# Will this change to a Trainium2 kernel pass its check?

The kernel runs 3 model parts in a row (vith, minicpm2, bitnet) on the 8 cores of one Trainium2 chip. It is written with Tile and Bass and kept as a source tree under src/, which a build step joins into one file. The check builds it, runs it in the instruction-level simulator with the race detector on, and compares the outputs with a reference. The source before the change passes.

## The change

~~~diff
--- a/src/bitnet/norm.py
+++ b/src/bitnet/norm.py
@@ -18,6 +18,6 @@
     hT = k.kept["b.h1T"] = k.sbuf("b.h1T", [128, KT, BATCH])
     yield from rows.turned_norm(k, ("b.ss", "b.hn"), x[:BATCH, :], k.packed["bitnet_g_a"], hT)
     xres = k.kept["b.xres"] = k.sbuf("b.xres", [128, QC])
-    pid = nc.sync.partition_id()
-    nc.sync.dma_start(out=xres[:BATCH, :], in_=x[:BATCH, bass.ds(pid * QC, QC)])
+    pid = nc.scalar.partition_id()
+    nc.scalar.dma_start(out=xres[:BATCH, :], in_=x[:BATCH, bass.ds(pid * QC, QC)])
 
--- a/src/common/down.py
+++ b/src/common/down.py
@@ -1,21 +1,18 @@
 from src.common import transpose
 from src.common.kit import ALU
-from src.common.layer import SHARE, WIDE
 from src.common.weave import Wait
 from src.common.weave_cost import BIG, LANDED, pe
 CHUNKS = ((0, 512), (512, 1024), (1024, 1536))
 def scatter_shares(k, c, g, hid, w):
-    got = k.kept[f"{c.tag}.got{g.tag}"] = k.traffic.receive(g.tag, [[128, 8, SHARE]] * g.n)
+    got = k.kept[f"{c.tag}.got{g.tag}"] = k.traffic.receive(g.tag, [[128, 8, c.e]] * g.n)
     for n, i in enumerate(g.tiles):
-        part = k.sbuf(f"{c.tag}.part{i}", [128, WIDE])
+        part = k.sbuf(f"{c.tag}.part{i}", [128, c.d])
         for b, (lo, hi) in enumerate(CHUNKS):
             hi = min(hi, c.d)
             ps = k.bank(g, [128, hi - lo])
             for m in range(c.tiles):
                 k.nc.tensor.matmul(ps[:], hid[: c.rows, m, 128 * n : 128 * n + 128], w[: c.rows, m, lo:hi], start=m == 0, stop=m == c.tiles - 1)
             transpose.copy(k, "act" if b == 1 else "dve", part[:, lo:hi], ps[:])
-            if b == 0 and c.d < WIDE:
-                transpose.copy(k, "dve", part[:, c.d :], part[:, : WIDE - c.d])
             yield pe(c.tiles, hi - lo)
         x = k.traffic.piece([got[n]])
         x.scatter(got[n][:], part[:], "R (S u) (o f) -> S (o u) R f", o=8)
@@ -23,13 +20,13 @@
     yield Wait(LANDED if g.n == 1 else BIG)
 def sum_shares(k, c, g, x1):
     nc, got = k.nc, k.kept[f"{c.tag}.got{g.tag}"]
-    y = k.kept[f"{c.tag}.y{g.tag}"] = k.sbuf(f"{c.tag}.y{g.tag}", [128, g.n, SHARE])
+    y = k.kept[f"{c.tag}.y{g.tag}"] = k.sbuf(f"{c.tag}.y{g.tag}", [128, g.n, c.e])
     for t in range(g.n):
-        ps = k.bank(g, [128, SHARE])
+        ps = k.bank(g, [128, c.e])
         for r in range(8):
             nc.tensor.matmul(ps[:], k.ident[:], got[t][:, r, :], start=r == 0, stop=r == 7)
         nc.vector.scalar_tensor_tensor(out=y[:, t, :], in0=ps[:], scalar=c.branch, in1=x1[:, t, :], op0=ALU.mult, op1=ALU.add)
-        yield pe(8, SHARE)
+        yield pe(8, c.e)
 def deliver(k, c, g, out):
     whole = k.traffic.whole[c.tag]
     y, lo = k.kept[f"{c.tag}.y{g.tag}"], 128 * g.first
@@ -38,6 +35,6 @@
     for t in range(g.n):
         x.gather(rows[128 * t : 128 * t + 128, :], y[:, t, :], "R (o u) f -> S (R u) (o f)", o=8)
     x.arrive()
-    k.nc.sync.dma_start(out=out[lo : lo + g.tokens, :], in_=rows[:, : c.d])
+    k.nc.sync.dma_start(out=out[lo : lo + g.tokens, :], in_=rows)
     yield 0.0
 
--- a/src/common/exchange.py
+++ b/src/common/exchange.py
@@ -3,7 +3,7 @@
 SEMAPHORES = 30
 SLOTS = {"f": (7680, 6144), "b": (9216, 9216)}
 HELD = {"x": 5120}
-WHOLE = {"v": (512, 1536), "m": (512, 1536)}
+WHOLE = {"v": (512, 1280), "m": (512, 1536)}
 _BYTES = {**{f"{c}{n}": size for c, sizes in SLOTS.items() for n, size in enumerate(sizes)}, **HELD}
 REGIONS = [(f"x.{name}", size, ("end",)) for name, size in _BYTES.items()]
 class Traffic:
--- a/src/common/layer.py
+++ b/src/common/layer.py
@@ -1,6 +1,4 @@
 from dataclasses import dataclass
-WIDE = 1536
-SHARE = WIDE // 8
 @dataclass(frozen=True)
 class Prompt:
     tag: str
--- /dev/null
+++ b/src/common/widen.py
@@ -0,0 +1,34 @@
+from src.common.kit import ALU
+def pieces(narrow, wide):
+    e, w, f, out = narrow // 8, wide // 8, 0, []
+    while f < wide:
+        (to, at), (from_, col) = divmod(f, w), divmod(f % narrow, e)
+        n = min(w - at, e - col)
+        out.append((to, at, from_, col, n))
+        f += n
+    return out
+def groups(narrow, wide):
+    found = {}
+    for to, at, from_, col, n in pieces(narrow, wide):
+        found.setdefault((at, col, n), []).append((to, from_))
+    e, w = narrow // 8, wide // 8
+    cover = [(0, 0, e), (e, 0, w - e)]
+    order = [g for g in cover if g in found] + sorted(g for g in found if g not in cover)
+    assert order[:2] == cover
+    return [(*g, found[g]) for g in order]
+def prepare(k, region, narrow, wide):
+    table = groups(narrow, wide)
+    t = k.sbuf(region, [128, len(table), 128])
+    k.nc.gpsimd.memset(t[:], 0.0)
+    for g, (_, _, _, moves) in enumerate(table):
+        for to, from_ in moves:
+            d = t[:, g, 16 * to : 16 * to + 16]
+            k.nc.gpsimd.affine_select(out=d, in_=d, pattern=[[-1, 16]], compare_op=ALU.not_equal, fill=1.0, base=-16 * from_, channel_multiplier=1)
+    return t, table
+def widen(k, g, moved, rows, out):
+    t, table = moved
+    ps = k.bank(g, [128, out.shape[-1]])
+    for n, (at, col, count, _) in enumerate(table):
+        k.nc.tensor.matmul(ps[:, at : at + count], t[:, n, :], rows[:, col : col + count], start=n < 2, stop=n >= len(table) - 2, skip_group_check=True)
+    k.nc.scalar.copy(out=out, in_=ps[:])
+
--- a/src/minicpm2/enter.py
+++ b/src/minicpm2/enter.py
@@ -1,12 +1,16 @@
-from src.common import down, norms, owner
+from src.common import down, norms, owner, widen
 from src.common.weave import Wait
 from src.common.weave_cost import OUT
 from src.minicpm2.config import CFG, D
 from src.vith.config import CFG as VITH
 def run(k, g):
     owner.blank_mix(k, CFG, g)
-    yield from down.sum_shares(k, VITH, g, k.kept[f"v.x1e{g.tag}"])
+    yield from down.sum_shares(k, VITH, g, k.kept[f"v.x1d{g.tag}"])
+    x = k.kept[f"m.x{g.tag}"] = k.sbuf(f"m.x{g.tag}", [128, g.n, CFG.e])
+    for t in range(g.n):
+        widen.widen(k, g, k.kept["widen"], k.kept[f"v.y{g.tag}"][:, t, :], x[:, t, :])
+        yield 0.6
     yield Wait(OUT)
-    h = yield from norms.own_rms(k, CFG, g, "m.n1", k.kept[f"v.y{g.tag}"], k.own["minicpm2_g_a"], D)
+    h = yield from norms.own_rms(k, CFG, g, "m.n1", x, k.own["minicpm2_g_a"], D)
     owner.gather_turned(k, CFG, g, "h1", h)
 
--- a/src/minicpm2/mid.py
+++ b/src/minicpm2/mid.py
@@ -6,7 +6,7 @@
     yield from k.stream.need("m.wo")
     yield Wait(LANDED)
     mz = owner.turned_mix(k, CFG, g)
-    yield from owner.output_product(k, CFG, g, mz, k.kept["m.wo"], k.kept[f"v.y{g.tag}"])
+    yield from owner.output_product(k, CFG, g, mz, k.kept["m.wo"], k.kept[f"m.x{g.tag}"])
     x1 = k.kept[f"m.x1{g.tag}"]
     yield Wait(OUT)
     h = yield from norms.own_rms(k, CFG, g, "m.n2", x1, k.own["minicpm2_g_m"], D)
--- a/src/minicpm2/plan.py
+++ b/src/minicpm2/plan.py
@@ -1,5 +1,4 @@
 from src.common.group import BULK, FAST
-from src.common.layer import SHARE, WIDE
 from src.minicpm2.config import COLS, D, KT, MINE, MT, WIDTH
 E = D // 8
 BOTH = lambda s: (f"{s}.f", f"{s}.b")
@@ -7,7 +6,7 @@
     t, n = g.tag, g.n
     enter, qkv, att, mid, mlp = ((f"m.{s}.{t}",) for s in ("in", "qkv", "att", "mid", "mlp"))
     return [
-        (f"m.n1s{t}", 2 * n * 4, enter), (f"m.n1j{t}", E * 4, enter), (f"m.n1h{t}", n * E * 2, enter),
+        (f"m.x{t}", n * E * 2, mid), (f"m.n1s{t}", 2 * n * 4, enter), (f"m.n1j{t}", E * 4, enter), (f"m.n1h{t}", n * E * 2, enter),
         (f"m.h1T{t}", KT * n * 32, qkv), (f"m.h1g{t}", 8 * KT * n * 32, qkv),
         *[(f"m.{s}{j}{t}", n * b, qkv) for s, b in (("raw", 256), ("ra", 512), ("rb", 512)) for j in range(2)], (f"m.vT{t}", n * 256, qkv),
         (f"m.negmax{t}", n * MINE * 2, att), (f"m.rs{t}", MINE * 4, att), *[(f"m.p{j}{t}", 4 * MINE * 256, att) for j in range(2)],
@@ -16,8 +15,8 @@
         (f"m.n2s{t}", 2 * n * 4, mid), (f"m.n2j{t}", E * 4, mid), (f"m.n2h{t}", n * E * 2, mid),
         (f"m.h2T{t}", KT * n * 32, mlp), (f"m.h2g{t}", 8 * KT * n * 32, mlp),
         *[(f"m.silu{j}{t}", n * 512, mlp) for j in range(2)], (f"m.hid{t}", MT * n * 256, mlp),
-        *[(f"m.part{i}", WIDE * 2, mlp) for i in g.tiles], *[(f"m.got{i}", 8 * SHARE * 2, mlp) for i in g.tiles],
-        (f"m.y{t}", n * SHARE * 2, (f"out.m{t}", "b.norm") if t == "f" else (f"out.m{t}",)),
+        *[(f"m.part{i}", D * 2, mlp) for i in g.tiles],
+        (f"m.y{t}", n * E * 2, (f"out.m{t}", "b.norm") if t == "f" else (f"out.m{t}",)),
     ]
 REGIONS = [
     *[(f"m.w{n}", KT * c * 2, BOTH("m.qkv")) for n, c in (("q", COLS), ("k", WIDTH), ("v", WIDTH))],
--- a/src/schedule.py
+++ b/src/schedule.py
@@ -7,7 +7,7 @@
 from src.bitnet import plan as b_plan
 from src.bitnet import qkv as b_qkv
 from src.bitnet import weights as b_weights
-from src.common import consts, down, exchange, owner
+from src.common import consts, down, exchange, owner, widen
 from src.common.group import BULK, FAST
 from src.common.weave import weave
 from src.minicpm2 import attention as m_attention
@@ -32,7 +32,7 @@
 PACKED = b_config.PACKED
 OWN_BYTES = 2 * sum(n // 8 for _, n in OWN_ROWS)
 ALWAYS = [("c.ident", 256), ("c.ident32", 512), ("c.ones", 256), ("c.cols", 512), ("c.eps", 32), ("c.masks", 512), ("c.swap", 256),
-          ("c.unit", 512), ("c.own", OWN_BYTES), ("c.packed", 4 * sum(n // 128 for _, n in PACKED))]
+          ("c.unit", 512), ("c.own", OWN_BYTES), ("c.widen", 10 * 256), ("c.packed", 4 * sum(n // 128 for _, n in PACKED))]
 LONG = ["b.turn", "m.turn", "m.q", "m.k", "m.v", "v.mzf", "v.mzb", "v.xresf", "v.xresb", "v.qk", "v.v"]
 FIRST = [("c.cols16", 256), ("c.eighths", OWN_BYTES), ("c.spread", 256), ("c.packed16", 2 * sum(n // 128 for _, n in PACKED))]
 REGIONS = [*[(n, b, ("end",)) for n, b in ALWAYS], *[(n, b, ("prepare",)) for n, b in FIRST], *v_plan.REGIONS, *m_plan.REGIONS, *b_plan.REGIONS, *exchange.REGIONS]
@@ -48,6 +48,7 @@
     for g in (FAST, BULK):
         owner.blank_mix(k, v_config.CFG, g)
     m_qkv.prepare(k)
+    k.kept["widen"] = widen.prepare(k, "c.widen", v_config.D, m_config.D)
     v_start.run(k)
     k.kept["prepare"] = own, columns
 def _prepare(k):
--- a/src/vith/mid.py
+++ b/src/vith/mid.py
@@ -1,6 +1,5 @@
 from src.common import norms, owner
 from src.common.kit import ALU, F32
-from src.common.layer import SHARE, WIDE
 from src.common.weave import Wait
 from src.common.weave_cost import LANDED, OUT
 from src.vith.config import CFG, D
@@ -15,18 +14,6 @@
     yield Wait(OUT)
     h = yield from norms.own_layer_norm(k, CFG, g, "v.n2", x1, sums[:], k.own["vith_g_m"], k.own["vith_b_m"], D)
     owner.gather_turned(k, CFG, g, "h2", h)
-    x1d = k.sbuf(f"v.x1d{g.tag}", [128, g.n, e], F32)
+    x1d = k.kept[f"v.x1d{g.tag}"] = k.sbuf(f"v.x1d{g.tag}", [128, g.n, e], F32)
     nc.vector.tensor_tensor(out=x1d[:], in0=x1[:], in1=k.own["vith_b_down"].unsqueeze(1).to_broadcast([128, g.n, e]), op=ALU.add)
-    x1e = k.kept[f"v.x1e{g.tag}"] = k.sbuf(f"v.x1e{g.tag}", [128, g.n, SHARE], F32)
-    rows = lambda o: slice(16 * o, 16 * o + 16)
-    k.stream.send([x1e, x1d], [(x1e[rows(to), :, at : at + n], x1d[rows(from_), :, col : col + n]) for to, at, from_, col, n in pieces()], ahead=16)
-def pieces():
-    out, e, f = [], D // 8, 0
-    while f < WIDE:
-        to, at = divmod(f, SHARE)
-        from_, col = divmod(f % D, e)
-        n = min(SHARE - at, e - col)
-        out.append((to, at, from_, col, n))
-        f += n
-    return out
 
--- a/src/vith/plan.py
+++ b/src/vith/plan.py
@@ -1,20 +1,19 @@
 from src.common.group import BULK, FAST
-from src.common.layer import SHARE, WIDE
 from src.vith.config import COLS, D, KT, MINE, MT, WIDTH
 E = D // 8
 BOTH = lambda s: (f"{s}.f", f"{s}.b")
 def _group(g):
     t, n = g.tag, g.n
-    att, mid, mlp, end = ((f"{s}.{t}",) for s in ("v.att", "v.mid", "v.mlp", "m.mid"))
+    att, mid, mlp = ((f"{s}.{t}",) for s in ("v.att", "v.mid", "v.mlp"))
     return [
         (f"v.p0{t}", n * 1024, att), (f"v.p1{t}", n * 1024, att), (f"v.negmax{t}", n * MINE * 2, att), (f"v.rs{t}", MINE * 4, att),
         (f"v.mix{t}", n * COLS * 2, mid), (f"v.mixg{t}", n * E * 2, mid), (f"v.mz{t}", n * KT * 96, mid),
         (f"v.x1{t}", n * E * 4, mid), (f"v.sum{t}", n * 4, mid), (f"v.xres{t}", n * E * 4, mid),
         (f"v.n2s{t}", 3 * n * 4, mid), (f"v.n2j{t}", E * 4, mid), (f"v.n2h{t}", n * E * 2, mid),
-        (f"v.x1d{t}", n * E * 4, mlp), (f"v.x1e{t}", n * SHARE * 4, mlp),
+        (f"v.x1d{t}", n * E * 4, (f"m.in.{t}",)),
         (f"v.h2T{t}", KT * n * 32, mlp), (f"v.h2g{t}", 8 * KT * n * 32, mlp), (f"v.hid{t}", MT * n * 256, mlp),
-        *[(f"v.part{i}", WIDE * 2, mlp) for i in g.tiles], *[(f"v.got{i}", 8 * SHARE * 2, mlp) for i in g.tiles],
-        (f"v.y{t}", n * SHARE * 2, (*end, f"out.v{t}")),
+        *[(f"v.part{i}", D * 2, mlp) for i in g.tiles],
+        (f"v.y{t}", n * E * 2, (f"m.in.{t}", f"out.v{t}")),
     ]
 REGIONS = [
     *[(f"v.xt{i}", 2 * D, ("start",)) for i in range(4)], *[(f"v.hn{i}", 2 * D, ("start",)) for i in range(4)],
~~~

## Review

The first question is which lines of src/ name the traffic, the receive slots, the bank function, the tiles v.y, m.y, x1d, x1e, and the names WIDE and SHARE that the change removes.

~~~text
$ grep -rnE 'WIDE\b|SHARE\b|def bank|def receive|def piece|def sbuf|x1e|x1d|v\.y|m\.y|\.whole|skip_group_check|partition_id' src
src/minicpm2/plan.py:2:from src.common.layer import SHARE, WIDE
src/minicpm2/plan.py:19:        *[(f"m.part{i}", WIDE * 2, mlp) for i in g.tiles], *[(f"m.got{i}", 8 * SHARE * 2, mlp) for i in g.tiles],
src/minicpm2/plan.py:20:        (f"m.y{t}", n * SHARE * 2, (f"out.m{t}", "b.norm") if t == "f" else (f"out.m{t}",)),
src/minicpm2/enter.py:8:    yield from down.sum_shares(k, VITH, g, k.kept[f"v.x1e{g.tag}"])
src/minicpm2/enter.py:10:    h = yield from norms.own_rms(k, CFG, g, "m.n1", k.kept[f"v.y{g.tag}"], k.own["minicpm2_g_a"], D)
src/minicpm2/mid.py:9:    yield from owner.output_product(k, CFG, g, mz, k.kept["m.wo"], k.kept[f"v.y{g.tag}"])
src/common/down.py:3:from src.common.layer import SHARE, WIDE
src/common/down.py:8:    got = k.kept[f"{c.tag}.got{g.tag}"] = k.traffic.receive(g.tag, [[128, 8, SHARE]] * g.n)
src/common/down.py:10:        part = k.sbuf(f"{c.tag}.part{i}", [128, WIDE])
src/common/down.py:17:            if b == 0 and c.d < WIDE:
src/common/down.py:18:                transpose.copy(k, "dve", part[:, c.d :], part[:, : WIDE - c.d])
src/common/down.py:26:    y = k.kept[f"{c.tag}.y{g.tag}"] = k.sbuf(f"{c.tag}.y{g.tag}", [128, g.n, SHARE])
src/common/down.py:28:        ps = k.bank(g, [128, SHARE])
src/common/down.py:32:        yield pe(8, SHARE)
src/common/down.py:34:    whole = k.traffic.whole[c.tag]
src/common/kit.py:11:    def sbuf(self, region, shape, dtype=BF16):
src/common/kit.py:13:    def bank(self, g, shape, dtype=F32):
src/common/layer.py:2:WIDE = 1536
src/common/layer.py:3:SHARE = WIDE // 8
src/common/exchange.py:13:        self.whole = {name: k.nc.dram_tensor(f"{name}_whole", list(shape), k.bf16) for name, shape in WHOLE.items()}
src/common/exchange.py:14:        self.outs = [*(t[:] for t in self.slots.values()), *(t[:, :] for t in self.whole.values())]
src/common/exchange.py:15:    def receive(self, chain, shapes):
src/common/exchange.py:26:    def piece(self, outs):
src/vith/plan.py:2:from src.common.layer import SHARE, WIDE
src/vith/plan.py:14:        (f"v.x1d{t}", n * E * 4, mlp), (f"v.x1e{t}", n * SHARE * 4, mlp),
src/vith/plan.py:16:        *[(f"v.part{i}", WIDE * 2, mlp) for i in g.tiles], *[(f"v.got{i}", 8 * SHARE * 2, mlp) for i in g.tiles],
src/vith/plan.py:17:        (f"v.y{t}", n * SHARE * 2, (*end, f"out.v{t}")),
src/vith/mid.py:3:from src.common.layer import SHARE, WIDE
src/vith/mid.py:18:    x1d = k.sbuf(f"v.x1d{g.tag}", [128, g.n, e], F32)
src/vith/mid.py:19:    nc.vector.tensor_tensor(out=x1d[:], in0=x1[:], in1=k.own["vith_b_down"].unsqueeze(1).to_broadcast([128, g.n, e]), op=ALU.add)
src/vith/mid.py:20:    x1e = k.kept[f"v.x1e{g.tag}"] = k.sbuf(f"v.x1e{g.tag}", [128, g.n, SHARE], F32)
src/vith/mid.py:22:    k.stream.send([x1e, x1d], [(x1e[rows(to), :, at : at + n], x1d[rows(from_), :, col : col + n]) for to, at, from_, col, n in pieces()], ahead=16)
src/vith/mid.py:23:def pieces():
src/vith/mid.py:25:    while f < WIDE:
src/vith/mid.py:26:        to, at = divmod(f, SHARE)
src/vith/mid.py:28:        n = min(SHARE - at, e - col)
src/vith/weights.py:13:    pid = nc.gpsimd.partition_id()
src/bitnet/norm.py:14:    e.gather(x[:, :X1], k.kept["m.yf"][:, 0, :], "R (o u) f -> S (R u) (o f)", o=8)
src/bitnet/norm.py:21:    pid = nc.sync.partition_id()
~~~

The lines show x1e built by a queued copy in src/vith/mid.py, receive, whole and piece in src/common/exchange.py, and bank in src/common/kit.py line 13. The change narrows what scatter_shares receives and the v_whole tensor. How does exchange.py place receive slots and count semaphores, and can a narrower share still fit its views?

~~~text
$ cat -n src/common/exchange.py | sed -n '1,80p'
1	from contextlib import contextmanager
2	CHIP = [list(range(8))]
3	SEMAPHORES = 30
4	SLOTS = {"f": (7680, 6144), "b": (9216, 9216)}
5	HELD = {"x": 5120}
6	WHOLE = {"v": (512, 1536), "m": (512, 1536)}
7	_BYTES = {**{f"{c}{n}": size for c, sizes in SLOTS.items() for n, size in enumerate(sizes)}, **HELD}
8	REGIONS = [(f"x.{name}", size, ("end",)) for name, size in _BYTES.items()]
9	class Traffic:
10	    def __init__(self, k):
11	        self.taken, self.turn = 0, dict.fromkeys(SLOTS, 1)
12	        self.slots = {name: k.sbuf(f"x.{name}", [128, size // 2]) for name, size in _BYTES.items()}
13	        self.whole = {name: k.nc.dram_tensor(f"{name}_whole", list(shape), k.bf16) for name, shape in WHOLE.items()}
14	        self.outs = [*(t[:] for t in self.slots.values()), *(t[:, :] for t in self.whole.values())]
15	    def receive(self, chain, shapes):
16	        self.turn[chain] = turn = 1 - self.turn[chain]
17	        views, at = [], 0
18	        for shape in shapes:
19	            n = 1
20	            for m in shape[1:]:
21	                n *= m
22	            view = self.slots[f"{chain}{turn}"][:, at : at + n]
23	            views.append(view if len(shape) == 2 else view.rearrange("p (a b) -> p a b", a=shape[1]))
24	            at += (n + 15) // 16 * 16
25	        return views
26	    def piece(self, outs):
27	        self.taken += 1
28	        return Piece(self.handle, self.handle.sems[self.taken - 1], list(outs))
29	class Piece:
30	    def __init__(self, handle, sem, outs):
31	        self.handle, self.sem, self.outs, self.due = handle, sem, outs, 0
32	    def gather(self, out, in_, pattern, **sizes):
33	        self.due += self.handle.remote_dma_broadcast_einops(out, in_, remote_sem=self.sem, repeat=pattern, sizes=sizes or None)
34	    def scatter(self, out, in_, pattern, **sizes):
35	        self.due += self.handle.remote_dma_broadcast_einops(out, in_, remote_sem=self.sem, rearrange=pattern, sizes=sizes or None)
36	    def arrive(self):
37	        self.handle.wait_inc(self.sem, self.due, acquire=self.outs)
38	@contextmanager
39	def traffic(k):
40	    k.traffic = Traffic(k)
41	    with k.tc.collective(replica_groups=CHIP, shared_outs=k.traffic.outs, sems=SEMAPHORES) as k.traffic.handle:
42	        yield
~~~

exchange.py lines 16 to 25 show slots alternating per chain and packed by element count, so 1280-element views stay inside the same slot; lines 30 to 37 take semaphore amounts from the handle's own return value. How do sbuf and bank in src/common/kit.py place tiles?

~~~text
$ cat -n src/common/kit.py | sed -n '1,80p'
1	from concourse import mybir
2	BF16, F32 = mybir.dt.bfloat16, mybir.dt.float32
3	ACT, ALU, AXIS = mybir.ActivationFunctionType, mybir.AluOpType, mybir.AxisListType
4	class Kit:
5	    bf16 = BF16
6	    def __init__(self, tc, ins, outs, arena, banks):
7	        self.tc, self.nc, self.ins, self.outs = tc, tc.nc, ins, outs
8	        self.arena, self.banks = arena, banks
9	        self.kept = {}
10	        self.turn = {}
11	    def sbuf(self, region, shape, dtype=BF16):
12	        return self.arena.tile(region, shape, dtype)
13	    def bank(self, g, shape, dtype=F32):
14	        at = self.turn[g.tag] = (self.turn.get(g.tag, -1) + 1) % len(g.banks)
15	        return self.banks.tile(g.banks[at], shape, dtype)
~~~

The placement of regions and their release points decides whether m.x, c.widen, and v.y and v.x1d with their changed ends can collide with others. Where in src/schedule.py are the phases named m.in, mlp and out.v ordered, and what stands ahead of widen.prepare there?

~~~text
$ cat -n src/schedule.py | sed -n '1,80p'
1	from src.bitnet import attention as b_attention
2	from src.bitnet import cache as b_cache
3	from src.bitnet import config as b_config
4	from src.bitnet import mlp as b_mlp
5	from src.bitnet import norm as b_norm
6	from src.bitnet import oproj as b_oproj
7	from src.bitnet import plan as b_plan
8	from src.bitnet import qkv as b_qkv
9	from src.bitnet import weights as b_weights
10	from src.common import consts, down, exchange, owner
11	from src.common.group import BULK, FAST
12	from src.common.weave import weave
13	from src.minicpm2 import attention as m_attention
14	from src.minicpm2 import config as m_config
15	from src.minicpm2 import enter as m_enter
16	from src.minicpm2 import mid as m_mid
17	from src.minicpm2 import mlp as m_mlp
18	from src.minicpm2 import plan as m_plan
19	from src.minicpm2 import qkv as m_qkv
20	from src.minicpm2 import rotation as m_rotation
21	from src.minicpm2 import weights as m_weights
22	from src.vith import attention as v_attention
23	from src.vith import config as v_config
24	from src.vith import mid as v_mid
25	from src.vith import mlp as v_mlp
26	from src.vith import plan as v_plan
27	from src.vith import start as v_start
28	from src.vith import weights as v_weights
29	SHARDS = {**v_config.SHARDS, **m_config.SHARDS, **b_config.SHARDS}
30	COLUMNS = [*v_config.COLUMNS, *b_config.COLUMNS]
31	OWN_ROWS = [*v_config.OWN_ROWS, *m_config.OWN_ROWS]
32	PACKED = b_config.PACKED
33	OWN_BYTES = 2 * sum(n // 8 for _, n in OWN_ROWS)
34	ALWAYS = [("c.ident", 256), ("c.ident32", 512), ("c.ones", 256), ("c.cols", 512), ("c.eps", 32), ("c.masks", 512), ("c.swap", 256),
35	          ("c.unit", 512), ("c.own", OWN_BYTES), ("c.packed", 4 * sum(n // 128 for _, n in PACKED))]
36	LONG = ["b.turn", "m.turn", "m.q", "m.k", "m.v", "v.mzf", "v.mzb", "v.xresf", "v.xresb", "v.qk", "v.v"]
37	FIRST = [("c.cols16", 256), ("c.eighths", OWN_BYTES), ("c.spread", 256), ("c.packed16", 2 * sum(n // 128 for _, n in PACKED))]
38	REGIONS = [*[(n, b, ("end",)) for n, b in ALWAYS], *[(n, b, ("prepare",)) for n, b in FIRST], *v_plan.REGIONS, *m_plan.REGIONS, *b_plan.REGIONS, *exchange.REGIONS]
39	def _start(k):
40	    k.packed = {}
41	    v_start.load(k)
42	    consts.make(k)
43	    own = consts.load_own_rows(k, OWN_ROWS)
44	    v_weights.load_residual(k)
45	    columns = consts.load_columns(k, "c.cols", COLUMNS, k.nc.gpsimd)
46	    m_rotation.load(k)
47	    k.packed.update(consts.packed_columns(k, "c.packed", PACKED, k.nc.gpsimd))
48	    for g in (FAST, BULK):
49	        owner.blank_mix(k, v_config.CFG, g)
50	    m_qkv.prepare(k)
51	    v_start.run(k)
52	    k.kept["prepare"] = own, columns
53	def _prepare(k):
54	    own, columns = k.kept["prepare"]
55	    k.own = consts.own_rows(k, BULK, OWN_ROWS, own)
56	    v_weights.residual(k)
57	    k.cols = consts.columns(k, "c.cols", BULK, *columns)
58	    yield 0.5
59	    b_cache.rotation(k)
60	    m_rotation.prepare(k)
61	    yield 1.0
62	F, B = (FAST,), (BULK,)
63	LEAD = [
64	    ("v.att.f", v_attention.run, F), ("v.mid.f", v_mid.run, F), ("v.mlp.f", v_mlp.run, F),
65	    ("m.in.f", m_enter.run, F), ("m.qkv.f", m_qkv.run, F), ("m.att.f", m_attention.run, F), ("m.mid.f", m_mid.run, F), ("m.mlp.f", m_mlp.run, F),
66	    ("b.norm", b_norm.run, ()), ("b.qkv", b_qkv.run, ()), ("b.attn", b_attention.run, ()), ("b.oproj", b_oproj.run, ()),
67	    ("b.up", b_mlp.up, ()), ("b.down", b_mlp.down, ()),
68	]
69	FILL = [
70	    ("prepare", _prepare, ()), ("v.att.b", v_attention.run, B), ("v.mid.b", v_mid.run, B),
71	    ("v.mlp.b", v_mlp.run, B), ("m.in.b", m_enter.run, B),
72	    ("out.vf", down.deliver, None), ("out.vb", down.deliver, None),
73	    ("b.keys", b_cache.turn, ()), ("m.qkv.b", m_qkv.run, B), ("m.att.b", m_attention.run, B),
74	    ("m.mid.b", m_mid.run, B), ("m.mlp.b", m_mlp.run, B), ("m.out.b", m_mlp.out, B),
75	    ("out.mf", down.deliver, None), ("out.mb", down.deliver, None),
76	]
77	LOADS = [*v_weights.LOADS, *m_weights.LOADS, *b_weights.LOADS]
78	OUT = {"out.vf": (v_config.CFG, FAST, 0), "out.vb": (v_config.CFG, BULK, 0), "out.mf": (m_config.CFG, FAST, 1), "out.mb": (m_config.CFG, BULK, 1)}
79	def _made(k, stage, function, args):
80	    if args is None:
~~~

kit.py shows bank rotating over the group's banks, and schedule.py shows the phases in LEAD and FILL with widen.prepare joining _start. Five hazards stand: start flags of two matmuls in one bank, stop flags that miss columns 0 to 95, region overlap or space, remote copies of 160 columns, and a core-number read on scalar. What do docs/ say of start and zeroing granularity?

~~~text
$ grep -rnE 'skip_group_check|start=True|start flag|zero region|pending.?zero|2 ?KB|accumulation group|partition_id|remote_dma_broadcast_einops' docs
(library or docs, not printed)
~~~

Since docs/ may only give prose, which files and lines in lib/concourse define skip_group_check, the zeroing done by start, partition_id, and remote_dma_broadcast_einops?

~~~text
$ grep -rnE 'skip_group_check|zero_region|pending_zero|def partition_id|def remote_dma_broadcast_einops|def wait_inc|accumulation group' lib/concourse
(library or docs, not printed)
~~~

docs pointed to trainium-docs/memories/02-psum.md lines 105 to 173, which say a start clears the has-written bits of the whole bank on the quadrants written, and lib/ pointed to tile.py 952 and bass.py 811 for remote copies. Here, do two starts in one bank undo the first group's sums, and does the simulator raise or only compute on when the check is skipped?

~~~text
$ cat -n docs/trainium-docs/memories/02-psum.md | sed -n '120,176p'
(library or docs, not printed)
~~~

What are the widths D of the two models and the banks of each group, and where is the arena that places c.widen, m.x, v.x1d and v.y?

~~~text
$ grep -rnE '^D\b|^D,|D = |Prompt\(|Group\(|banks|def e\b|def tile\(|class .*Arena|arena|partition_size|2048' src
src/main.py:2:from src.common.arena import Arena, Banks
src/main.py:9:    with tc.sbuf_pool(name="arena", bufs=1) as sbuf, tc.psum_pool(name="banks", bufs=1) as psum:
src/minicpm2/config.py:2:D, HEADS, WIDTH, HIDDEN = 1536, 24, 64, 3840
src/minicpm2/config.py:9:CFG = Prompt("m", D, ROWS, MT, BRANCH)
src/minicpm2/plan.py:24:    *[(f"m.{n}{s}", 4 * w * 2, ("prepare",)) for n in ("cos", "sin") for s, w in (("", 32), ("4", 128))], ("m.turn", 2048, BOTH("m.qkv")),
src/schedule.py:32:PACKED = b_config.PACKED
src/schedule.py:63:LEAD = [
src/schedule.py:87:        k.arena.over(stage)
src/schedule.py:89:    k.arena.reserve([n for n, *_ in (*exchange.REGIONS, *ALWAYS)] + LONG)
src/common/weave_cost.py:1:LANDED = 5.0
src/common/kit.py:6:    def __init__(self, tc, ins, outs, arena, banks):
src/common/kit.py:8:        self.arena, self.banks = arena, banks
src/common/kit.py:12:        return self.arena.tile(region, shape, dtype)
src/common/kit.py:14:        at = self.turn[g.tag] = (self.turn.get(g.tag, -1) + 1) % len(g.banks)
src/common/kit.py:15:        return self.banks.tile(g.banks[at], shape, dtype)
src/common/layer.py:15:    def e(self):
src/common/arena.py:3:BANK = 2048
src/common/arena.py:4:class Arena:
src/common/arena.py:27:    def tile(self, region, shape, dtype, top=False):
src/common/arena.py:45:    def tile(self, bank, shape, dtype):
src/common/stream.py:4:AHEAD = 3
src/common/stream.py:14:        while self.pending and self.k.arena.fits(self.pending[0].region, SPARE):
src/common/stream.py:48:        return self.k.arena.tile(region, shape, self.k.bf16, top=True)
src/common/consts.py:3:MASKED = -1e30
src/common/exchange.py:5:HELD = {"x": 5120}
src/common/group.py:6:    banks: tuple
src/common/group.py:19:ALL = Group("a", (0, 1, 2, 3), (0, 1, 2, 3, 4, 5, 6, 7))
src/common/group.py:20:FAST = Group("f", (0,), (0, 1, 2))
src/common/group.py:21:BULK = Group("b", (1, 2, 3), (3, 4, 5, 6, 7))
src/vith/config.py:2:D, HEADS, WIDTH, HIDDEN = 1280, 16, 80, 5120
src/vith/config.py:9:CFG = Prompt("v", D, 128, MT, 1.0)
src/vith/config.py:16:PACKED = [("vith_g_a", D), ("vith_b_a", D)]
src/build.py:3:The modules import each other as usual, by full path: "from src.common.arena import place", "from src.common import arena".
src/build.py:155:LOADED = {}
src/bitnet/config.py:1:D, KT, BATCH, MINE = 2560, 20, 96, 12
src/bitnet/config.py:17:PACKED = [("bitnet_g_a", D), ("bitnet_g_m", D)]
src/bitnet/cache.py:8:    kn, kT = k.kept["b.kn"], k.arena.tile("b.kT", [128, PAIRS * 128], k.bf16, top=True)
~~~

02-psum.md lines 126, 156, 166 and 173 answer: a start clears the bits of the whole bank on the quadrants written, later start=False matmuls overwrite where the bits are clear, and with the check skipped no error message reports that one group's start cleared another's bits. vith D is 1280 and minicpm2 D is 1536. On memory, how does src/common/arena.py place the added c.widen and m.x, and how does Banks guard a bank's tile?

~~~text
$ cat -n src/common/arena.py | sed -n '1,60p'
1	from concourse import mybir
2	USABLE = 206 * 1024
3	BANK = 2048
4	class Arena:
5	    def __init__(self, pool, regions):
6	        self.pool, self.count, self.peak = pool, 0, 0
7	        self.live = {}
8	        self.size = {name: (size + 31) // 32 * 32 for name, size, _ in regions}
9	        self.open = {name: {*last} for name, _, last in regions}
10	        assert len(self.size) == len(regions), "a region is listed twice"
11	    def _place(self, size, top):
12	        taken = sorted(self.live.values())
13	        gaps, at = [], 0
14	        for o, n in [*taken, (USABLE, 0)]:
15	            if o - at >= size:
16	                gaps.append((at, o))
17	            at = max(at, o + n)
18	        assert gaps, f"no room for {size} bytes in {sorted((o, n, r) for r, (o, n) in self.live.items())}"
19	        return gaps[-1][1] - size if top else gaps[0][0]
20	    def fits(self, region, spare):
21	        free = USABLE - sum(n for _, n in self.live.values())
22	        taken = [0, *(o + n for o, n in sorted(self.live.values()))], [*(o for o, _ in sorted(self.live.values())), USABLE]
23	        return free >= self.size[region] + spare and max(b - a for a, b in zip(*taken)) >= self.size[region]
24	    def reserve(self, regions):
25	        for r in regions:
26	            self.live[r] = (self._place(self.size[r], False), self.size[r])
27	    def tile(self, region, shape, dtype, top=False):
28	        need = 2 if dtype == mybir.dt.bfloat16 else 4
29	        for n in shape[1:]:
30	            need *= n
31	        assert need <= self.size[region], f"{region}: {need} bytes in {self.size[region]}"
32	        if region not in self.live:
33	            self.live[region] = (self._place(self.size[region], top), self.size[region])
34	            self.peak = max(self.peak, sum(n for _, n in self.live.values()))
35	        self.count += 1
36	        return self.pool.tile([128, *shape[1:]], dtype, name=f"{region.replace('.', '_')}_{self.count}", offset=self.live[region][0])
37	    def over(self, stage):
38	        for region in [r for r in self.live if stage in self.open[r]]:
39	            self.open[region].discard(stage)
40	            if not self.open[region]:
41	                del self.live[region]
42	class Banks:
43	    def __init__(self, pool):
44	        self.pool, self.count = pool, 0
45	    def tile(self, bank, shape, dtype):
46	        self.count += 1
47	        return self.pool.tile(shape, dtype, name=f"bank{bank}_{self.count}", offset=bank * BANK)
~~~

Still open is when regions end, since v.x1d now ends at m.in, v.y once both m.in and out.v are over, and m.x at m.mid. How do the lines of src/schedule.py after line 79 bind stages to release points, and does reserve at line 89 cover c.widen?

~~~text
$ cat -n src/schedule.py | sed -n '79,125p'
79	def _made(k, stage, function, args):
80	    if args is None:
81	        c, g, n = OUT[stage]
82	        return stage, lambda: function(k, c, g, k.outs[n])
83	    return stage, lambda: function(k, *args)
84	def run(k):
85	    log = []
86	    def over(stage):
87	        k.arena.over(stage)
88	        k.stream.pump()
89	    k.arena.reserve([n for n, *_ in (*exchange.REGIONS, *ALWAYS)] + LONG)
90	    with k.tc.manual_schedule(), exchange.traffic(k):
91	        _start(k)
92	        over("start")
93	        weave([[_made(k, *s) for s in LEAD], [_made(k, *s) for s in FILL]], over, log)
94	    return log
~~~

The vith remote copies now carry 160-column pieces and v_whole has 1280 columns. Among the hits, lib/concourse/bass.py line 811 and tile.py line 952 define the broadcast. What shape or size limits does the bass.py definition state, so that the views still fit?

~~~text
$ cat -n lib/concourse/bass.py | sed -n '811,885p'
(library or docs, not printed)
~~~

The bitnet norm moves its residual load and core-number read from sync to scalar, which the change shows at lines 21 and 22. What stands ahead of that load in src/bitnet/norm.py, and what does it wait on there?

~~~text
$ cat -n src/bitnet/norm.py | sed -n '1,30p'
1	import concourse.bass as bass
2	from src.bitnet import rows
3	from src.bitnet.config import BATCH, D, KT, QC, X1
4	from src.common import down
5	from src.common.group import FAST
6	from src.common.weave import Wait
7	from src.common.weave_cost import LANDED
8	from src.minicpm2.config import CFG as MINICPM
9	def run(k):
10	    nc, x = k.nc, k.traffic.slots["x"]
11	    yield from down.sum_shares(k, MINICPM, FAST, k.kept["m.x1f"])
12	    k.traffic.receive("f", [])
13	    e = k.traffic.piece([x[:, :X1]])
14	    e.gather(x[:, :X1], k.kept["m.yf"][:, 0, :], "R (o u) f -> S (R u) (o f)", o=8)
15	    e.arrive()
16	    yield Wait(LANDED)
17	    nc.vector.tensor_copy(out=x[:BATCH, X1:], in_=x[:BATCH, : D - X1])
18	    hT = k.kept["b.h1T"] = k.sbuf("b.h1T", [128, KT, BATCH])
19	    yield from rows.turned_norm(k, ("b.ss", "b.hn"), x[:BATCH, :], k.packed["bitnet_g_a"], hT)
20	    xres = k.kept["b.xres"] = k.sbuf("b.xres", [128, QC])
21	    pid = nc.sync.partition_id()
22	    nc.sync.dma_start(out=xres[:BATCH, :], in_=x[:BATCH, bass.ds(pid * QC, QC)])
~~~

norm.py lines 10 to 22 show the scalar load reads the x slot after the arrival at line 15 and the copy at line 17; what scalar holds ahead of it, and the limits of the remote copies, those lines did not show. The question now is whether the check reports wrong values from the second start flag in widen.

## Verdict

1. The change drops the queued copy that built x1e with 192-column shares (src/vith/mid.py line 22); sum_shares now yields 160-column rows and widen moves them to 192 columns by matmul.
2. D is 1280 and 1536, so groups gathers the output of pieces into ten groups. Order: (0,0,160), (160,0,32), (0,32,128), (0,64,96), (0,96,64), (0,128,32), (32,0,160), (64,0,128), (96,0,96), (128,0,64), as column, source column, count.
3. The first two have start=True in one bank: kit.py lines 13 to 15 and arena.py line 47 place ps there. 02-psum.md lines 126 and 156: the second start clears the bits of columns 0 to 159. Group three then overwrites columns 0 to 127, and (32,0,160) overwrites 128 to 159. Group one fed shares 0 and 5, which later groups fill with zeros there, so features 0 to 159 and 960 to 1119 become zero.
4. skip_group_check silences the lint and opens no group (lines 169 and 173), so the missing stop on some columns likely raises nothing.
5. Lifetimes: v.x1d and v.y last through m.in, m.x through m.mid, matching their readers in enter.py and mid.py; over (arena.py lines 37 to 41) frees after the last stage. No sharing is seen.
6. Open: total space with c.widen, limits of 160-column remote copies, and the scalar queue in norm.py lines 21 and 22. They weigh less than step 3.

Forecast: wrong values.

## The check

~~~text
tile_stack_vith_minicpm2_bitnet.py: 43 modules, 1398 lines
Relative error of output 0 in the simulator: 3.725e-03
Relative error of output 1 in the simulator: 4.627e-01
Relative error of output 2 in the simulator: 6.154e-01
E   AssertionError: relative error 4.626638e-01 > 2e-2 in output 1
E   assert 0.4626638090085485 < 0.02
1 failed
~~~

## Finding the cause

Output 0 passes at 3.725e-03, while output 1 fails at 4.627e-01 and output 2 stands at 6.154e-01, so no error beyond wrong values came. Which line of src/common/widen.py sets the start flags in the changed tree, and does another matmul in src/ skip the group check?

~~~text
$ grep -rnE 'start=|skip_group_check|cover' src
src/minicpm2/mlp.py:16:                nc.tensor.matmul(ps[:ROWS, :], w[:, f, ROWS * m : ROWS * m + ROWS], owner.tokens(g, h, f), start=f == 0, stop=f == KT - 1)
src/minicpm2/attention.py:15:            nc.tensor.matmul(ps[:, :n], q[:WIDTH, i, h, :], kk[:WIDTH, :n], start=True, stop=False)
src/minicpm2/attention.py:16:            nc.tensor.matmul(ps[:, 128 * i : n], k.ident[:], k.masks[:, 0, :], start=False, stop=True)
src/minicpm2/attention.py:26:            nc.tensor.matmul(ps[:], kk[: AUG + 1, 128 * j : 128 * j + 128], q[: AUG + 1, i, :, :], start=True, stop=i != j)
src/minicpm2/attention.py:28:                nc.tensor.matmul(ps[:], k.ident[:], k.masks[:, 1:2, :].to_broadcast([128, MINE, 128]), start=False, stop=True)
src/minicpm2/attention.py:35:                nc.tensor.matmul(ps[:, h, :], p[:, j, h, :], v[:, j, :], start=j == 0, stop=j == i)
src/minicpm2/qkv.py:20:    nc.tensor.matmul(swapped[:], k.swap[:], raw[:], start=True, stop=True)
src/minicpm2/qkv.py:38:                nc.tensor.matmul(ps[row : row + 64, :], w[:, f, c : c + 64], owner.tokens(g, h, f), start=f == 0, stop=f == KT - 1)
src/minicpm2/qkv.py:45:        nc.tensor.matmul(ps[:WIDTH, :], wv[:, f, :], owner.tokens(g, h, f), start=f == 0, stop=f == KT - 1)
src/common/down.py:14:                k.nc.tensor.matmul(ps[:], hid[: c.rows, m, 128 * n : 128 * n + 128], w[: c.rows, m, lo:hi], start=m == 0, stop=m == c.tiles - 1)
src/common/down.py:27:            nc.tensor.matmul(ps[:], k.ident[:], got[t][:, r, :], start=r == 0, stop=r == 7)
src/common/owner.py:29:                    nc.tensor.matmul(ps[32 * j : 32 * j + 32, :], mz[:, f, t, 16 - 16 * half : 48 - 16 * half], w[:, f, at : at + c.e], start=first, stop=last)
src/common/widen.py:15:    cover = [(0, 0, e), (e, 0, w - e)]
src/common/widen.py:16:    order = [g for g in cover if g in found] + sorted(g for g in found if g not in cover)
src/common/widen.py:17:    assert order[:2] == cover
src/common/widen.py:32:        k.nc.tensor.matmul(ps[:, at : at + count], t[:, n, :], rows[:, col : col + count], start=n < 2, stop=n >= len(table) - 2, skip_group_check=True)
src/common/consts.py:65:        nc.tensor.matmul(ps[:], k.spread[:8, :, :].rearrange("o a b -> o (a b)"), raw[:8, first : first + n], start=True, stop=True)
src/common/softmax.py:8:        k.nc.tensor.matmul(ps[at : at + 1, j, :], columns[:, j : j + 1], k.ident[:], start=True, stop=True)
src/common/norms.py:23:    nc.tensor.matmul(ps[:], k.unit[:].rearrange("p o u -> p (o u)"), s[:, : g.n], start=True, stop=True)
src/common/norms.py:37:    nc.tensor.matmul(ps[:], unit, sums, start=True, stop=True)
src/common/norms.py:43:    nc.tensor.matmul(ps[:], unit, sq, start=True, stop=True)
src/vith/start.py:41:            nc.tensor.matmul(outs[n], hT[:, t, :], w[n][:, t, :], start=t == 0, stop=t == KT - 1 and n < 2)
src/vith/start.py:42:    nc.tensor.matmul(outs[2], k.ones[0:1, :], k.kept["v.bv"][0:1, :], start=False, stop=True)
src/vith/mlp.py:14:            nc.tensor.matmul(ps[:], w[:, f, 128 * m : 128 * m + 128], owner.tokens(g, h, f), start=f == 0, stop=f == KT - 1)
src/vith/attention.py:14:            nc.tensor.matmul(ps[:], qk[:WIDTH, h, 128 * i : 128 * i + 128], qk[:WIDTH, MINE + h, :], start=True, stop=True)
src/vith/attention.py:29:                nc.tensor.matmul(ps[:, s, :], qk[: AUG + 1, MINE + h, keys], qk[: AUG + 1, h, lo:hi], start=True, stop=True)
src/vith/attention.py:38:                nc.tensor.matmul(ps[:, h, :], probs[h][:, j, 128 * t : 128 * t + 128], v[:, j, h, :], start=j == 0, stop=j == 3)
src/vith/qkv.py:19:                nc.tensor.matmul(ps[:WIDTH, :], w[:, f, c : c + WIDTH], hT[:, f, :], start=f == 0, stop=f == KT - 1)
src/vith/qkv.py:27:            nc.tensor.matmul(ps[:], hT[:, f, 128 * i : 128 * i + 128], w[:, f, 2 * COLS : 3 * COLS], start=f == 0, stop=False)
src/vith/qkv.py:28:        nc.tensor.matmul(ps[:], k.ones[0:1, :], k.kept["v.rows"][0:1, 0:COLS], start=False, stop=True)
src/bitnet/mlp.py:13:            nc.tensor.matmul(ps[:BATCH, :], hT[:, f, :], w[:, f, :], start=f == 0, stop=f == KT - 1)
src/bitnet/mlp.py:36:        nc.tensor.matmul(ps[:BATCH, :], hidg[:ROWS, r, BATCH * m : BATCH * m + BATCH], w[:ROWS, t, :], start=t == 0, stop=t == 31)
src/bitnet/attention.py:20:    nc.tensor.matmul(ps[:], k.kept["b.turn"][:], raw[:, : 25 * MINE], start=True, stop=True)
src/bitnet/attention.py:36:            nc.tensor.matmul(_of_pair(sT, h, j), kT[:, 128 * (KV * j + h) : 128 * (KV * j + h) + 128], _of_pair(q, h, j), start=True, stop=True)
src/bitnet/attention.py:45:        nc.tensor.matmul(logits[:HALF, a, 128:129], prod[:, rows], k.ones[:, 0:1], start=True, stop=True)
src/bitnet/attention.py:64:        nc.tensor.matmul(both[:, 0, rows], probs[a][:HALF, :128], ds[a][:HALF, :HALF], start=True, stop=True)
src/bitnet/attention.py:65:        nc.tensor.matmul(both[:, 1, rows], probs[a][:HALF, 128:129].to_broadcast([HALF, 128]), ds[a][:HALF, :HALF], start=True, stop=True)
src/bitnet/attention.py:75:            nc.tensor.matmul(_of_pair(mix, h, j), v[:, KV * j + h, :], _of_pair(pT, h, j), start=True, stop=True)
src/bitnet/qkv.py:15:            nc.tensor.matmul(to, hT[:, f, :], w[:, f, :], start=f == 0, stop=f == KT - 1)
src/bitnet/oproj.py:18:        nc.tensor.matmul(ps[:BATCH, :], mixo[:, f, :], w[:, f, :], start=f == 0, stop=f == KT - 1)
~~~

The grep answers: line 32 of src/common/widen.py gives start=True to the first two groups, and its skip_group_check is the sole one listed in src/. Lines 16 and 17 fix the order of those two. The question is whether a start on the first matmul alone brings outputs 1 and 2 inside the tolerance.

The message names output 1, at 4.627e-01 against 2e-2; output 0 passes. Line 32 of src/common/widen.py sets start=n < 2. Matmul 0 writes columns 0 to 159 of ps and sets their has-written bits. Matmul 1 writes columns 160 to 191 with start=True, and that start clears the bits of the whole bank. Matmul 2, (0, 32, 128), then overwrites columns 0 to 127, and matmul 6, (32, 0, 160), overwrites columns 128 to 159. Shares 0 and 5 were fed there by matmul 0 and get zeros, so features 0 to 159 and 960 to 1119 of m.x are lost before norms.own_rms reads them. The skipped group check lets it pass without an error. Output 2 follows from m.y of the fast group.

~~~diff
--- a/src/common/widen.py
+++ b/src/common/widen.py
@@ -29,6 +29,6 @@
     t, table = moved
     ps = k.bank(g, [128, out.shape[-1]])
     for n, (at, col, count, _) in enumerate(table):
-        k.nc.tensor.matmul(ps[:, at : at + count], t[:, n, :], rows[:, col : col + count], start=n < 2, stop=n >= len(table) - 2, skip_group_check=True)
+        k.nc.tensor.matmul(ps[:, at : at + count], t[:, n, :], rows[:, col : col + count], start=n == 0, stop=n >= len(table) - 2, skip_group_check=True)
     k.nc.scalar.copy(out=out, in_=ps[:])
 
~~~

The check likely passes. The start of matmul 0 clears the whole bank's bits once, matmul 1 overwrites columns 160 to 191 because their bits are clear, and matmuls 2 to 9 add. Output 0 should stay at 3.725e-03, and outputs 1 and 2 should fall below 2e-2.

~~~text
tile_stack_vith_minicpm2_bitnet.py: 43 modules, 1398 lines
Relative error of output 0 in the simulator: 3.725e-03
Relative error of output 1 in the simulator: 4.157e-03
Relative error of output 2 in the simulator: 7.280e-03
1 passed
~~~

## Why

In src/common/widen.py, line 32 set start=n < 2, so in each call two matmuls into the tile ps carried start=True. By 02-psum.md (lines 126, 127 and 166), such a start clears the has-written bits of the whole 2 KiB bank on the 32-partition quadrants written, and a later start=False matmul overwrites where that left a bit clear. The second start, for columns 160 to 191, thus cleared the bits of columns 0 to 159, and later matmuls overwrote the first one's result there. Changing only that flag to n == 0 took output 1 from 4.627e-01 to 4.157e-03 and output 2 from 6.154e-01 to 7.280e-03. The runs isolate the flag, but print no column of ps. In these runs, a second start in widen's ps ahead of matmuls still to add to the first one's columns failed, and one start on the first matmul held.

Read before the verdict: src/common/exchange.py:1-80, src/common/kit.py:1-80, src/schedule.py:1-80, docs/trainium-docs/memories/02-psum.md:120-176, src/common/arena.py:1-60, src/schedule.py:79-125, lib/concourse/bass.py:811-885, src/bitnet/norm.py:1-30.
